# Will this change to a Trainium2 kernel pass its check?

The kernel runs 3 model parts in a row (gemma, jetmoe, whisper) on the 8 cores of one Trainium2 chip. It is written with Tile and Bass and kept as a source tree under src/, which a build step joins into one file. The check builds it, runs it in the instruction-level simulator with the race detector on, and compares the outputs with a reference. The source before the change passes.

## The change

~~~diff
--- a/src/common/plan.py
+++ b/src/common/plan.py
@@ -29,8 +29,8 @@
     "late": (180608, 3712),
     "keep": (184320, 23808),
 }
-DENSE = {"w": (0, 24576), "hid": (110592, 11264), "x": (57344, 16384)}
-WHISPER_LOADED = [(32768, 18880), (86208, 3904)]
+DENSE = {"w": (0, 24576), "hid": (110592, 11264), "x": (65728, 16384)}
+WHISPER_LOADED = [(32768, 32960), (86208, 3904)]
 WHISPER = {
     "remote": (0, 32768),
     "first": (32768, 57344),
--- a/src/jetmoe/down.py
+++ b/src/jetmoe/down.py
@@ -86,6 +86,7 @@
 def down_section(k, p):
     with k.sections.timed("down", cut_done(k, p)):
         down_pieces(k, p, range(0, COMPLETE[0] + 2))
+        k.tc.mark_branch_hint_location("overflow", "LikelyTaken")
         turn_ahead(k, p, 0)
         down_pieces(k, p, range(COMPLETE[0] + 2, COMPLETE[1] + 2))
         turn_ahead(k, p, 1)
--- a/src/jetmoe/order.py
+++ b/src/jetmoe/order.py
@@ -111,10 +111,11 @@
     down_section(k, p)
 def send_first(k):
     k.ahead_sent = [send_ahead(k, 0)]
+    k.ex.settle()
+    return k.nc.gpsimd.nop()
 def fallback(k):
-    k.ex.settle()
     flag = k.nc.values_load(k.flag[:], min_val=0, max_val=(N_CORES + 2) * E)
-    with k.tc.If(flag > 0, preferred_fallthrough_block=False, label="overflow"):
+    with k.tc.If(flag > 0, preferred_fallthrough_block=True, label="overflow"):
         recompute_dense(k)
 def handed(k, m, tokens):
     return turned_pairs(k, m, tokens)
--- a/src/schedule.py
+++ b/src/schedule.py
@@ -48,9 +48,10 @@
     jetmoe.load_routed(j, 3)
 def jetmoe_to_whisper(j, w):
     whisper.load(w)
-    jetmoe.send_first(j)
+    whisper.load_k(w, jetmoe.send_first(j))
     jetmoe.fallback(j)
+    whisper.open_exchange(w)
+    w.others = jetmoe.others(j, w.background, w.next_bank)
     whisper.take_input(w, j.ex, partial(jetmoe.handed, j), lambda: jetmoe.announce_ahead(j))
-    w.others = jetmoe.others(j, w.background, w.next_bank)
     w.drips += jetmoe.collections(j)
 
--- a/src/whisper/loads.py
+++ b/src/whisper/loads.py
@@ -19,7 +19,7 @@
     ins = k.ins
     heads, own = (2, [P, 5, 320]), [P, NK, CW]
     first, rest = vectors(k)
-    k.space.lay(k, "first", w_qkv=(3, own), mem=(NF, [P, D]), w_ck=heads, w_oO=[P, NC, CW], w_oC=[P, 2, CW])
+    k.space.lay(k, "first", w_qkv=(3, own), w_ck=heads, mem=(NF, [P, D]), w_oO=[P, NC, CW], w_oC=[P, 2, CW])
     k.space.lay(k, "first", w_cq=own, w_cv=heads)
     k.space.lay(k, "wide", w_coO=[P, NC, CW], w_coC=[64, 4, CW])
     memr = tiles_of(ins["mem"])
@@ -35,10 +35,10 @@
     w_cq = whole(k.w_cq, runs(ins["w_cq"], NK))
     k.stream.load("whisper_x", [*first, *w_qkv])
     k.stream.load("whisper_rows", rest)
-    k.k_loads = [mem[0], *halves(k.w_ck, wck), *mem[1:4], *w_o]
-    k.next_loads = [*mem[4:6], w_cq, *halves(k.w_cv, wcv)]
+    k.k_loads = [mem[0], *halves(k.w_ck, wck), *mem[1:3]]
+    k.next_loads = [mem[3], *w_o, *mem[4:6], w_cq, *halves(k.w_cv, wcv)]
 def load_k(k, after):
-    k.stream.load("whisper_k", k.k_loads, after=after, flight=IN_FLIGHT)
+    k.stream.load("whisper_k", k.k_loads, after=after)
 def load_next(k, after):
     k.stream.load("whisper_next", k.next_loads, after=after, flight=IN_FLIGHT)
 def load_late(k, after):
--- a/src/whisper/order.py
+++ b/src/whisper/order.py
@@ -40,51 +40,54 @@
     load_input(k)
     make_zeros(k, "first")
     constants(k)
+def open_exchange(k):
+    k.remote = remote_tiles(k)
+    k.ex = Exchange(k.net, [tile[:] for tile in k.remote], sends=19, lanes=1, stream="whisper", tally=True)
+    k.background = Background(k, kv_units(k), conflicts)
 def take_input(k, exchange, summands, announce):
     k.nc.scalar.preload_act_table_set("natural_log_exp_and_others")
+    for g in range(3):
+        k.others[f"turn{g}"]()
+    k.background.settle()
+    x = input_columns(k, exchange, summands, announce)
+    run(x, 1)
     k.lnA, out = feature_columns(k, k.rowsA, k.early_tile, "lnA", "columns")
     out()
-    fold_qkv(k, 0)
-    x = input_columns(k, exchange, summands, announce)
-    run(x, 1)
-    fold_qkv(k, 1)
     run(x)
-    fold_qkv(k, 2)
+    for i in range(3):
+        fold_qkv(k, i)
     k.fold_qkv.split()
-    k.remote = remote_tiles(k)
-    k.ex = Exchange(k.net, [tile[:] for tile in k.remote], sends=19, lanes=1, tally=True)
-    k.background = Background(k, kv_units(k), conflicts)
+    k.background.run("T00 T01 k_bias K00a")
     spread_qkv(k)
+    k.background.run("K01a K00b K01b")
 def self_attention(k):
     run, warm, others = k.background.run, partial(keep_warm, k), k.others
     project_qkv(k, 0)
-    load_k(k, k.mark["x"])
     project_qkv(k, 1)
+    load_next(k, k.mark["x"])
     more_constants(k)
     evacuate_qk(k)
     swap_c(k)
-    others["turn0"]()
     project_qkv(k, 2)
+    run("T10")
     self_transposes(k)
-    others["turn1"]()
+    run("T11")
     self_scores(k, 0)
     self_scores(k, 1)
     evacuate_v(k)
-    others["turn2"]()
-    run("T00 T01 k_bias K00a K01a")
-    warm(1, 0)
+    run("T20 K10 K11 T21")
     self_softmax(k, 0)
     self_softmax(k, 1)
     self_mix_transpose(k, (0, 1))
-    run("K00b K01b")
+    run("M0")
     self_mix(k, (0, 1))
     gather_mixO(k)
-    run("T10 T11 T20")
+    run("K20")
     self_transposes_c(k)
-    run("K10")
+    run("K21")
     self_scores(k, 2)
     self_softmax(k, 2)
-    run("K11")
+    run("T30 T31")
     self_mix_transpose(k, (2,))
     warm(1, 4)
     self_mix(k, (2,))
@@ -98,11 +101,10 @@
     run, others = k.background.run, k.others
     row_tables(k)
     late_constants(k)
-    run("own T21 M0 K20 K21 T30 T31")
+    run("own")
     k.background.settle()
     k.res1 = residual(k, k.xb, 4, 0, "res1")
     o_projection(k, lambda: run("K30"), lambda: run("norms"))
-    load_next(k, k.mark["o"])
     others["send2"]()
     run("K31 M2")
     others["add_ahead"]()
~~~

## Review

The memory plan is in src/common/plan.py. Which byte ranges do DENSE, WHISPER_LOADED and WHISPER hold before the change, and which other plans overlap them?

~~~text
$ cat -n src/common/plan.py | sed -n '1,70p'
1	from src.common.arena import check_apart
2	CONST = (210688, 1568)
3	GEMMA = {
4	    "h2": (0, 18432),
5	    "hid0": (18432, 18432),
6	    "hid1": (36864, 18432),
7	    "hid2": (55296, 18432),
8	    "hid3": (73728, 18432),
9	    "wo": (92160, 9216),
10	    "wr": (101376, 9216),
11	    "w0": (110592, 24576),
12	    "w1": (135168, 24576),
13	    "w2": (159744, 24576),
14	    "keep": (184320, 26368),
15	}
16	GEMMA_Y = (162176, 18432)
17	JETMOE = {
18	    "ring": (0, 90112),
19	    "hs_all": (90112, 11264),
20	    "s_ahead": (106496, 512),
21	    "mine2": (105472, 1024),
22	    "mine0": (159744, 1536),
23	    "xT": (110592, 16384),
24	    "recv": (126976, 8192),
25	    "rows": (135168, 8064),
26	    "ws": (143232, 11264),
27	    "early": (154496, 5248),
28	    "x": (162176, 18432),
29	    "late": (180608, 3712),
30	    "keep": (184320, 23808),
31	}
32	DENSE = {"w": (0, 24576), "hid": (110592, 11264), "x": (57344, 16384)}
33	WHISPER_LOADED = [(32768, 18880), (86208, 3904)]
34	WHISPER = {
35	    "remote": (0, 32768),
36	    "first": (32768, 57344),
37	    "memT": (90112, 15360),
38	    "late": (106496, 28672),
39	    "wide": (143232, 15744),
40	    "work": (180608, 22080),
41	    "x": (208128, 2560),
42	    "gain": (212256, 32),
43	}
44	WHISPER_EARLY = {"early": (110592, 16384)}
45	GEMMA_BANKS = {
46	    "xT": (0, 1, 6), "rot": 7, "k": 2, "v": 3, "q": (4, 5),
47	    "scores": 6, "turned": 1, "mix": 7,
48	    "gain": (2, 3), "y": (2, 3), "row_y": 1, "row_x": 1, "sum_y": 0, "sum_x": 6, "x1T": 0, "r2": 6,
49	    "w_gate": (4, 2), "w_up": (5, 3),
50	    "w_gate_piped": (0, 2, 4), "w_up_piped": (1, 3, 5),
51	    "y2": (6, 5), "row_z": (0, 0, 0, 1), "sum_z": (7, 2, 7, 0),
52	}
53	DOWN_BANKS = ((0, 3), (3, 3), (6, 3), (9, 3), (12, 2), (14, 2))
54	CUT_BANKS = ({"vector": 0, "scalar": 1}, {"vector": 2, "scalar": 3}, {"vector": 4, "scalar": 5})
55	AHEAD_BANKS = (((6, 0, 6, None),), ((7, 0, 2, None), (6, 2, 2, 0)), ((7, 0, 6, 1),))
56	WHISPER_BANKS = {
57	    "columns": 0, "qkv_rows": 1, "qkv_gb": (2, 3), "x_own": 6,
58	    "qk": 6, "v": 7, "qk_turned": 5, "qkc_turned": 7,
59	    "self_scores": (6, 5, 7), "self_P": 6, "self_mix": 5,
60	    "project": (5, 6), "gram": 7,
61	    "memT": (0, 1),
62	    "cq_rows": 0, "cq_gb": 5, "cq": 7, "cq_turned": 7, "cqc": 5,
63	    "scores": (0, 3), "P": (0, 1, 3, 4), "norm": 0, "mix": 2, "mix_c": 5,
64	    "up_gb": 4, "x2_turned": 7, "up": (0, 1, 2, 3, 4), "ln3": 6, "down": (7, 5, 0), "reduce": 4,
65	}
66	KV_BANKS = [2, 3, 4]
67	KV_BANKS_BESIDE_SCORES = [6, 7]
68	check_apart([JETMOE[r] for r in ("ws", "early", "late")], [GEMMA[r] for r in ("hid0", "h2", "wo")])
69	check_apart([WHISPER["x"], *WHISPER_LOADED], DENSE.values())
70	check_apart([JETMOE[r] for r in ("mine0", "mine2")], [*DENSE.values(), *(WHISPER[r] for r in WHISPER)])
~~~

The old plan has WHISPER_LOADED at 32768 to 51648 and 86208 to 90112, DENSE x at 57344, and "first" at 32768 to 90112, all inside the JETMOE ring of 0 to 90112. The plan lines do not show who runs when; the order is likely set in src/whisper/order.py. What stands in the old load, take_input and self_attention sections, and where are the exchange, the background units and the turn steps used?

~~~text
$ cat -n src/whisper/order.py | sed -n '1,80p'
1	from functools import partial
2	from src.common.arena import Space
3	from src.common.exchange import Exchange
4	from src.common.matmul import keep_warm, make_zeros
5	from src.common.plan import KV_BANKS_BESIDE_SCORES, WHISPER, WHISPER_BANKS, WHISPER_EARLY
6	from src.common.program import Layer
7	from src.common.steps import Background, run
8	from src.whisper.config import OFFSETS
9	from src.whisper.cross_attn import (
10	    cross_mix, cross_norm, cross_out, cross_scores, cross_softmax, cross_spread, cross_transpose, gather_cmix,
11	)
12	from src.whisper.cross_kv import conflicts, kv_units, swap_k, swap_v
13	from src.whisper.cross_query import (
14	    cross_q, cross_q_products, cross_q_tiles, cross_qc_tile, fold_cq, spread_cq, swap_cq,
15	)
16	from src.whisper.loads import load_input, load_k, load_late, load_next, own_gain
17	from src.whisper.mlp import exchange_partials, final_residual, fold_up, gather_output, mlp, reduce_columns
18	from src.whisper.plan import input_tiles, remote_tiles
19	from src.whisper.project import co_projection, input_columns, o_projection, residual
20	from src.whisper.self_attn import (
21	    evacuate_qk, evacuate_v, fold_qkv, gather_mixC, gather_mixO, project_qkv, self_mix, self_mix_transpose, self_scores,
22	    self_softmax, self_transposes, self_transposes_c, spread_qkv, swap_c,
23	)
24	from src.whisper.vectors import constants, feature_columns, late_constants, more_constants, row_tables
25	class Whisper(Layer):
26	    offsets = OFFSETS
27	    def __init__(self, program):
28	        super().__init__(program, "whisper", Space(program.arena, "whisper", WHISPER, WHISPER_BANKS))
29	        self.early_tile = partial(Space(program.arena, "whisper", WHISPER_EARLY, {}).tile, "early")
30	        self.work_tile = partial(self.tile, "work")
31	        self.mark = {}
32	        self.oT = None
33	        self.drips = []
34	def drip(k, n=1):
35	    for _ in range(min(n, len(k.drips))):
36	        k.drips.pop(0)()
37	def begin(k):
38	    own_gain(k)
39	def load(k):
40	    load_input(k)
41	    make_zeros(k, "first")
42	    constants(k)
43	def take_input(k, exchange, summands, announce):
44	    k.nc.scalar.preload_act_table_set("natural_log_exp_and_others")
45	    k.lnA, out = feature_columns(k, k.rowsA, k.early_tile, "lnA", "columns")
46	    out()
47	    fold_qkv(k, 0)
48	    x = input_columns(k, exchange, summands, announce)
49	    run(x, 1)
50	    fold_qkv(k, 1)
51	    run(x)
52	    fold_qkv(k, 2)
53	    k.fold_qkv.split()
54	    k.remote = remote_tiles(k)
55	    k.ex = Exchange(k.net, [tile[:] for tile in k.remote], sends=19, lanes=1, tally=True)
56	    k.background = Background(k, kv_units(k), conflicts)
57	    spread_qkv(k)
58	def self_attention(k):
59	    run, warm, others = k.background.run, partial(keep_warm, k), k.others
60	    project_qkv(k, 0)
61	    load_k(k, k.mark["x"])
62	    project_qkv(k, 1)
63	    more_constants(k)
64	    evacuate_qk(k)
65	    swap_c(k)
66	    others["turn0"]()
67	    project_qkv(k, 2)
68	    self_transposes(k)
69	    others["turn1"]()
70	    self_scores(k, 0)
71	    self_scores(k, 1)
72	    evacuate_v(k)
73	    others["turn2"]()
74	    run("T00 T01 k_bias K00a K01a")
75	    warm(1, 0)
76	    self_softmax(k, 0)
77	    self_softmax(k, 1)
78	    self_mix_transpose(k, (0, 1))
79	    run("K00b K01b")
80	    self_mix(k, (0, 1))
~~~

src/whisper/order.py shows the old load_k after k.mark["x"] in self_attention, the remote tiles laid in take_input, and the turns spread between steps. What do jetmoe others turn0 to turn2, send_rest and open_root use, as src/jetmoe/order.py lists them?

~~~text
$ cat -n src/jetmoe/order.py | sed -n '119,185p'
119	def handed(k, m, tokens):
120	    return turned_pairs(k, m, tokens)
121	def announce_ahead(k):
122	    k.ex.announce(k.ahead_sent[0])
123	def open_root(k):
124	    k.ex_root = Exchange(k.net, [k.y[:]], sends=N_GROUPS * (TB - 1) + 1, lanes=1, stream="root")
125	def others(k, background, bank):
126	    steps, rows = {}, {}
127	    def send_rest():
128	        k.ahead_sent.append(send_ahead(k, 1))
129	    def send(g):
130	        background.settle()
131	        rows[g] = send_rows(k, g)
132	    def send_shared_rows():
133	        rows["shared"] = shared_rows_exchange(k)
134	    def add(g):
135	        if g == 0:
136	            k.ex.announce(rows["shared"])
137	        k.ex.announce(rows[g])
138	        background.play(sum_rows(k, g, bank))
139	    def add_ahead():
140	        k.ex.announce(k.ahead_sent[1])
141	        background.play(sum_ahead(k, bank))
142	    for g in range(N_GROUPS):
143	        steps[f"turn{g}"] = lambda g=g: background.play(turn_rows(k, g, bank))
144	        steps[f"send{g}"], steps[f"add{g}"] = (lambda g=g: send(g)), (lambda g=g: add(g))
145	    steps.update(send_rest=send_rest, send_shared=send_shared_rows, add_ahead=add_ahead, done=k.ex.settle)
146	    return dict(steps, open_root=lambda: open_root(k))
147	def collections(k):
148	    parts = [lambda g=g, b=b: collect(k, g, b) for g in range(N_GROUPS) for b in range(1, TB)]
149	    return [lambda: collect_ahead(k), *parts]
150	def collected(k):
151	    k.ex_root.root_arrived([k.y[:]])
152	    look_back(k.nc, [k.y])
153	    return [lambda _, b=b: store(k, b) for b in range(TB)]
~~~

The turn functions are named by src/jetmoe/order.py but may lie in another file. Where are turn_rows, turned_pairs, send_ahead, recompute_dense, next_bank and kv_banks defined and used over src?

~~~text
$ grep -rnE 'turn_rows|turned_pairs|send_ahead|recompute_dense|next_bank|kv_banks|mark\[|k_loads|next_loads|IN_FLIGHT|def input_columns|def conflicts|def start_after|def counted' src
src/jetmoe/fallback.py:132:def recompute_dense(k):
src/jetmoe/order.py:9:    collect_ahead, fill_table, make_spread, send_ahead, send_shared, sum_ahead, turned_pairs, weigh_ahead,
src/jetmoe/order.py:11:from src.jetmoe.combine import collect, send_rows, store, sum_rows, turn_rows
src/jetmoe/order.py:17:from src.jetmoe.fallback import overflow_counts, overflow_flag, overflow_limits, recompute_dense
src/jetmoe/order.py:113:    k.ahead_sent = [send_ahead(k, 0)]
src/jetmoe/order.py:118:        recompute_dense(k)
src/jetmoe/order.py:120:    return turned_pairs(k, m, tokens)
src/jetmoe/order.py:128:        k.ahead_sent.append(send_ahead(k, 1))
src/jetmoe/order.py:143:        steps[f"turn{g}"] = lambda g=g: background.play(turn_rows(k, g, bank))
src/jetmoe/ahead.py:36:def send_ahead(k, i):
src/jetmoe/ahead.py:57:def turned_pairs(k, m, tokens):
src/jetmoe/combine.py:5:def turn_rows(k, g, bank):
src/whisper/cross_kv.py:8:def conflicts(pending, name):
src/whisper/cross_kv.py:15:    k.kv_banks = list(KV_BANKS)
src/whisper/cross_kv.py:17:        k.kv_banks.append(k.kv_banks.pop(0))
src/whisper/cross_kv.py:18:        return k.kv_banks[-1]
src/whisper/cross_kv.py:19:    k.next_bank = bank
src/whisper/config.py:14:IN_FLIGHT = 4
src/whisper/config.py:15:LATE_IN_FLIGHT = 5
src/whisper/mlp.py:114:    unordered(k.tc, own, k.mark["cleared"], "ordered through rstd")
src/whisper/order.py:61:    load_k(k, k.mark["x"])
src/whisper/order.py:105:    load_next(k, k.mark["o"])
src/whisper/order.py:132:    k.kv_banks[:] = KV_BANKS_BESIDE_SCORES
src/whisper/order.py:138:    load_late(k, k.mark["qc"])
src/whisper/order.py:173:    k.background.load_rest(k.mark["x2s"])
src/whisper/project.py:6:def input_columns(k, exchange, summands, announce):
src/whisper/project.py:71:    k.mark[name + "s"] = k.ex.last_send
src/whisper/vectors.py:30:    k.mark["cleared"] = k.nc.gpsimd.memset(k.OUT[:], 0.0)
src/whisper/cross_query.py:34:    k.mark["qc"] = multiply_out(k, "vector", k.QC[0:64, 2 * NB : 120], "cqc", [(k.cqc[:], picked)])
src/whisper/loads.py:4:from src.whisper.config import CW, D, IN_FLIGHT, LATE_IN_FLIGHT, NC, NF, NK, NM, UP
src/whisper/loads.py:38:    k.k_loads = [mem[0], *halves(k.w_ck, wck), *mem[1:4], *w_o]
src/whisper/loads.py:39:    k.next_loads = [*mem[4:6], w_cq, *halves(k.w_cv, wcv)]
src/whisper/loads.py:41:    k.stream.load("whisper_k", k.k_loads, after=after, flight=IN_FLIGHT)
src/whisper/loads.py:43:    k.stream.load("whisper_next", k.next_loads, after=after, flight=IN_FLIGHT)
src/whisper/loads.py:54:    k.stream.load("whisper_late", loads, after=after, flight=LATE_IN_FLIGHT)
src/schedule.py:54:    w.others = jetmoe.others(j, w.background, w.next_bank)
src/common/sections.py:9:    def counted(self, name, kind, n):
src/common/ordering.py:3:def start_after(tc, what, instruction):
~~~

Hazards: dense x against first, the banks of the turn units, stream order of two open exchanges, the hint inside a section. Which banks and tiles does src/jetmoe/combine.py turn_rows use?

~~~text
$ cat -n src/jetmoe/combine.py | sed -n '1,70p'
1	from src.common.base import BF16, P, SP, ts
2	from src.common.evacuate import copy
3	from src.common.matmul import accumulate, turn
4	from src.jetmoe.config import GROUPS, ROWS, TB
5	def turn_rows(k, g, bank):
6	    first, n = GROUPS[g]
7	    def unit(u):
8	        def products():
9	            ps = k.bank(bank(), [P, n, P], BF16)
10	            blocks = [k.yw[:, first + a, u].rearrange("p s r -> p (s r)") for a in range(n)]
11	            k.last = turn(k.nc, [ps[:, a, :] for a in range(n)], blocks, k.const.ident)
12	            rows = k.y_send[g][:, u, :].rearrange("p (n c) -> p n c", c=P)
13	            return lambda: copy(k.nc, "scalar" if u else "vector", rows, ps[:])
14	        return products
15	    return [unit(u) for u in range(2)]
16	def send_rows(k, g):
17	    pattern = "R (S r) u f -> S (R r) u f"
18	    return k.ex.scatter(k.y_recv[g][:], k.y_send[g][:], pattern, announce=False)
19	def sum_rows(k, g, bank):
20	    first, n = GROUPS[g]
21	    n_units = 1 if n <= 4 else 2
22	    def unit(i):
23	        def products():
24	            cols = ts(i, n * P // n_units)
25	            sx = k.sx[0 : k.pair.shape[0], :][:, first * P + cols.start : first * P + cols.stop]
26	            ps = k.bank(bank(), [k.pair.shape[1], cols.stop - cols.start])
27	            pairs = [(k.pair[:], sx)] + [(k.weigh[:, u, :], k.y_recv[g][:, u, cols]) for u in range(2)]
28	            k.last = accumulate(k.nc, ps[:], pairs)
29	            return lambda: copy(k.nc, "scalar" if i else "vector", k.mine[g][:, cols], ps[:])
30	        return products
31	    return [unit(i) for i in range(n_units)]
32	def collect(k, g, b):
33	    first, n = GROUPS[g]
34	    cols = slice(first * P, (first + n) * P)
35	    k.ex_root.root(
36	        lambda rank: [(k.y[ts(rank, ROWS), b, cols], k.mine[g][ts(b - 1, ROWS), :])], [k.y[:]], own=True, wait=False
37	    )
38	def store(k, b):
39	    for _, rank in k.net.peers.arms([SP]):
40	        if not rank:
41	            k.stream.store([(k.out[ts(b, P), :], k.y[:, b, :])])
~~~

The turn side alone does not decide it. The units run by the background come from src/whisper/cross_kv.py, as the imports show. Which tiles and banks do the T, k_bias and K units use?

~~~text
$ cat -n src/whisper/cross_kv.py | sed -n '1,80p'
1	from src.common.base import ALU, BF16, F32, P, ts
2	from src.common.evacuate import copy, shifted
3	from src.common.matmul import accumulate, turn
4	from src.common.plan import KV_BANKS
5	from src.whisper.config import HF, NF, NK
6	from src.whisper.vectors import vector_units
7	ON_ACT = (1, 2)
8	def conflicts(pending, name):
9	    return pending[0] == "T" and name[0] != "T" and pending[1] == name[1]
10	def kv_units(k):
11	    nc = k.nc
12	    k.space.lay(k, "memT", memT=[P, NK, HF])
13	    k.space.lay(k, "remote", kn=[P, 2 * HF], kco=[P, HF], vn=[P, NF, 320])
14	    k.space.lay(k, "remote", F32, b_ckf=[P, 3])
15	    k.kv_banks = list(KV_BANKS)
16	    def bank():
17	        k.kv_banks.append(k.kv_banks.pop(0))
18	        return k.kv_banks[-1]
19	    k.next_bank = bank
20	    def frames(f):
21	        return slice(128 * f, 128 * f + 128)
22	    def transpose(f, half):
23	        def unit():
24	            pt = k.bank("memT", [P, 5, 128], BF16, turn=half)
25	            blocks = [k.mem[f][:, 5 * half + a :: NK] for a in range(5)]
26	            k.last = turn(nc, [pt[:, a, :] for a in range(5)], blocks, k.const.ident)
27	            dst = k.memT[:, 5 * half : 5 * half + 5, frames(f)]
28	            return lambda: copy(nc, "scalar" if half or f in ON_ACT else "vector", dst, pt[:])
29	        return unit
30	    def k_heads(f, n):
31	        cell = {}
32	        dst, bias = k.kn[:, HF * n + 128 * f : HF * n + 128 * f + 128], k.b_ckf[:, n : n + 1]
33	        cols = slice(192 * n, 192 * n + 128)
34	        def multiply(half):
35	            pairs = [(k.w_ck[half][:, a, cols], k.memT[:, 5 * half + a, frames(f)]) for a in range(5)]
36	            k.last = accumulate(nc, cell["ps"][:], pairs, start=half == 0, stop=half == 1)
37	        def first():
38	            cell["ps"] = k.bank(bank(), [P, 128])
39	            multiply(0)
40	        def second():
41	            multiply(1)
42	            return lambda: shifted(nc, "scalar" if n or f in ON_ACT else "vector", dst, cell["ps"][:], bias)
43	        def whole():
44	            first()
45	            return second()
46	        return first, second, whole
47	    def k_middle(f):
48	        def unit():
49	            ps = k.bank(bank(), [P, 128])
50	            for a in range(NK):
51	                for b in range(2):
52	                    nc.tensor.matmul(
53	                        ps[ts(b, 64), :], lhsT=k.w_ck[a // 5][:, a % 5, 128:192], rhs=k.memT[:, a, frames(f + b)],
54	                        start=a == 0, stop=a == NK - 1,
55	                    )
56	            def out():
57	                for b in range(2):
58	                    shifted(nc, "scalar", k.kco[0:64, frames(f + b)], ps[ts(b, 64), :], k.b_ckf[ts(b, 64), 2:3])
59	            return out
60	        return unit
61	    def v_frames(f):
62	        cell = {}
63	        def multiply(half):
64	            pairs = [(k.memT[:, 5 * half + a, frames(f)], k.w_cv[half][:, a, :]) for a in range(5)]
65	            k.last = accumulate(nc, cell["ps"][:], pairs, start=half == 0, stop=half == 1)
66	        def first():
67	            cell["ps"] = k.bank(bank(), [P, 320])
68	            multiply(0)
69	        def second():
70	            ps = cell["ps"]
71	            multiply(1)
72	            return lambda: nc.vector.tensor_tensor(out=k.vn[:, f, :], in0=ps[:], in1=k.b_cvb[:], op=ALU.add)
73	        return [first, second]
74	    k_bias, norms, own, v_bias = vector_units(k, bank)
75	    units = dict(k_bias=k_bias, norms=norms, own=own, v_bias=v_bias)
76	    for f in range(NF):
77	        v = v_frames(f)
78	        for n in range(2):
79	            units[f"T{f}{n}"] = transpose(f, n)
80	            for part, unit in zip(("a", "b", ""), k_heads(f, n)):
~~~

Those lines show turns on banks 2, 3, 4 and T units in banks 0 and 1. k_bias now runs before more_constants. Which tiles do k_bias, own and more_constants in src/whisper/vectors.py need and create?

~~~text
$ cat -n src/whisper/vectors.py | sed -n '1,80p'
1	import concourse.bass as bass
2	from src.common.base import ALU, AX, F32, P
3	from src.common.constants import diagonal, select, up_to_diagonal
4	from src.common.evacuate import copy
5	from src.common.matmul import spread_row
6	from src.whisper.config import CW, NA, NB, NK, T, TC
7	def constants(k):
8	    nc = k.nc
9	    k.mask = k.tile("first", "mask", [T, T])
10	    up_to_diagonal(nc.gpsimd, k.mask[:])
11	    k.second = k.tile("first", "second", [1, 2])
12	    nc.vector.memset(k.second[:, 0:1], 0.0)
13	    nc.vector.memset(k.second[:, 1:2], 1.0)
14	    k.row_of = k.tile("first", "row_of", [2, 2, T])
15	    for n in range(2):
16	        nc.vector.tensor_copy(k.row_of[:, n, :], k.const.ident[0:2, n : n + 1].broadcast_to([2, T]))
17	    k.space.lay(k, "first", QA=[P, 120], QB=[P, 120], QC=[P, 120])
18	    for t in (k.QA, k.QB, k.QC):
19	        nc.vector.memset(t[:], 0.0)
20	def more_constants(k):
21	    nc = k.nc
22	    k.every16 = k.tile("first", "every16", [P, 16])
23	    with nc.allow_low_precision("sums of one 1 and zeros"):
24	        nc.vector.tensor_reduce(
25	            out=k.every16[:], in_=k.const.ident[:].rearrange("p (r s) -> p s r", s=16), axis=AX.X, op=ALU.add
26	        )
27	def late_constants(k):
28	    for t in (k.kco, k.kcr):
29	        k.nc.gpsimd.memset(t[64:128, :], 0.0)
30	    k.mark["cleared"] = k.nc.gpsimd.memset(k.OUT[:], 0.0)
31	def row_tables(k):
32	    pool = k.nc.gpsimd
33	    k.space.lay(k, "first", sel=[120, 2, 128], tok=[120, 2, T], tokC=[120, TC])
34	    pool.memset(k.sel[:], 1.0)
35	    pool.memset(k.tok[:], 0.0)
36	    pool.memset(k.tokC[:], 0.0)
37	    for j, n in enumerate((NA, NB)):
38	        select(pool, k.sel[:, j, 0:64], ALU.is_ge, 0.0, n - 1, -1, 0)
39	        select(pool, k.sel[:, j, 64:128], ALU.is_ge, 0.0, -n, 1, 0)
40	        cols = k.tok[:, j, 0:NA] if j == 0 else k.tok[:, j, NA:T]
41	        diagonal(pool, cols)
42	        diagonal(pool, cols, n)
43	    diagonal(pool, k.tokC[:], 2 * NB)
44	def feature_columns(k, rows, tile, name, bank):
45	    nc, n = k.nc, rows.shape[0]
46	    ps = k.bank(bank, [P, NK, n])
47	    for a in range(NK):
48	        nc.tensor.matmul(ps[:, a, :], lhsT=rows[:, a::NK], rhs=k.const.ident[:n, :n], start=True, stop=True)
49	    cols = tile(name, [P, NK, n])
50	    return cols, lambda: copy(nc, "vector", cols[:], ps[:])
51	def own_columns(k, m):
52	    return bass.ds(k.col0 + m, CW // 2, 2)
53	def vector_units(k, bank):
54	    nc = k.nc
55	    def k_bias():
56	        ps = k.bank(bank(), [P, 3])
57	        one = k.const.ones[0:1, 0:1]
58	        for n in range(2):
59	            nc.tensor.matmul(ps[:, n : n + 1], lhsT=k.b_ck[:, 192 * n : 192 * n + 128], rhs=one, start=True, stop=True)
60	        for lo in (0, 64):
61	            nc.tensor.matmul(ps[lo : lo + 64, 2:3], lhsT=k.b_ck[:, 128:192], rhs=one, start=True, stop=True)
62	        return lambda: copy(nc, "vector", k.b_ckf[:], ps[:])
63	    def norms():
64	        k.lnB, out = feature_columns(k, k.rowsB, k.work_tile, "lnB", bank())
65	        return out
66	    def own():
67	        ps = k.bank(bank(), [80, 2, 7])
68	        for m in range(2):
69	            nc.tensor.matmul(
70	                ps[:, m, 0:4], lhsT=k.rowsB[:, own_columns(k, m)], rhs=k.const.ident[:4, :4], start=True, stop=True
71	            )
72	            nc.tensor.matmul(ps[:, m, 4:7], lhsT=k.rowsO[:, m::2], rhs=k.const.ident[:3, :3], start=True, stop=True)
73	        k.own = k.tile("work", "own", [80, 2, 7], F32)
74	        return lambda: copy(nc, "vector", k.own[:], ps[:])
75	    def v_bias():
76	        ps = k.bank(bank(), [P, 320])
77	        spread_row(nc, ps[:], k.b_cv[:], k.const)
78	        k.b_cvb = k.tile("work", "b_cv_bc", [P, 320])
79	        return lambda: copy(nc, "scalar", k.b_cvb[:], ps[:])
80	    return k_bias, norms, own, v_bias
~~~

The k_bias question goes with spread_qkv, since T00, T01, k_bias and K00a now stand between the fold and the spread. Which banks and tiles do fold_qkv and spread_qkv in src/whisper/self_attn.py keep live across that gap?

~~~text
$ cat -n src/whisper/self_attn.py | sed -n '1,70p'
1	import concourse.bass as bass
2	from src.common.base import BF16, F32, P, ts
3	from src.common.evacuate import copy
4	from src.common.matmul import accumulate, multiply_out, turn, turn_out
5	from src.common.softmax import divide, exponentials, row_maximum
6	from src.whisper.config import CW, NK, SCALE, T
7	from src.whisper.fold import Fold
8	def fold_qkv(k, i):
9	    if i == 0:
10	        k.fold_qkv = Fold(k, "qkv", k.early_tile, k.w_qkv, k.b_qkv)
11	    k.fold_qkv.products(i, k.lnA[:], "qkv_rows")
12	def spread_qkv(k):
13	    k.fold_qkv.spread("qkv_gb")
14	def project_qkv(k, n):
15	    if n == 0:
16	        k.qk_ps = k.bank("qk", [T, 2, CW])
17	        k.v_ps = k.bank("v", [T, CW])
18	    ps = k.v_ps[:] if n == 2 else k.qk_ps[:, n, :]
19	    last = accumulate(k.nc, ps, [(k.X0[:, a, :], k.w_qkv[n][:, a, :]) for a in range(NK)])
20	    k.mark.setdefault("x", last)
21	def evacuate_qk(k):
22	    k.fold_qkv.moments(k.ST0[:])
23	    k.qk = k.tile("work", "qk", [T, 2, CW])
24	    k.fold_qkv.apply(k.qk[:].rearrange("t n c -> t (n c)"), k.qk_ps[:].rearrange("t n c -> t (n c)"), 0, 2)
25	def evacuate_v(k):
26	    k.v = k.early_tile("v", [T, CW])
27	    k.fold_qkv.apply(k.v[:], k.v_ps[:], 2, 1)
28	def swap_c(k):
29	    def moves(par):
30	        at = (128, 0)[par]
31	        return [(1, [(k.qkc_in[:, n, :], k.qk[:, n, at : at + 32])]) for n in range(2)]
32	    k.ex.pair(moves)
33	def self_transposes(k):
34	    k.qkT = k.early_tile("qkT", [P, 2, T])
35	    turn_out(k, "vector", k.qkT[:], "qk_turned", [k.qk[:, n, bass.ds(k.o_at, 128)] for n in range(2)])
36	def self_transposes_c(k):
37	    ptc = k.bank("qkc_turned", [64, 2, T], BF16)
38	    k.qkcT = k.tile("work", "qkcT", [64, 2, T])
39	    for n in range(2):
40	        blocks = [k.qk[:, n, bass.ds(k.c_at, 32)], k.qkc_in[:, n, :]]
41	        turn(k.nc, [ptc[0:32, n, :], ptc[32:64, n, :]], blocks, k.const.ident)
42	    copy(k.nc, "vector", k.qkcT[:], ptc[:])
43	def self_scores(k, h):
44	    if h == 0:
45	        k.s_ps = [k.bank("self_scores", [T, T], turn=n) for n in range(2)]
46	        k.s_mx, k.s_nm, k.s_sum, k.s_rl = (k.tile("work", n, [T, 3], F32) for n in ("s_mx", "s_nm", "s_sum", "s_rl"))
47	        k.sP = k.tile("work", "sP", [T, 3, T])
48	    if h == 2:
49	        k.s_ps.append(k.bank("self_scores", [T, T], turn=2))
50	        q, kk = k.qkcT[:, 0, :], k.qkcT[:, 1, :]
51	    else:
52	        q, kk = k.qkT[ts(h, 64), 0, :], k.qkT[ts(h, 64), 1, :]
53	    s, hh = k.s_ps[h][:], slice(h, h + 1)
54	    accumulate(k.nc, s, [(k.const.ident[:T, :T], k.mask[:]), (q, kk)])
55	    row_maximum(k.nc, k.s_mx[:, hh], k.s_nm[:, hh], s, SCALE)
56	def self_softmax(k, h):
57	    hh = slice(h, h + 1)
58	    exponentials(k.nc, k.sP[:, h, :], k.s_ps[h][:], k.s_nm[:, hh], k.s_sum[:, hh], SCALE)
59	    divide(k.nc, k.sP[:, h, :], k.s_sum[:, hh], k.s_rl[:, hh])
60	def self_mix_transpose(k, heads):
61	    k.sPT = k.tile("work", "sPT" + ("O" if len(heads) == 2 else "C"), [T, len(heads), T])
62	    turn_out(k, "vector", k.sPT[:], "self_P", [k.sP[:, h, :] for h in heads])
63	def self_mix(k, heads):
64	    nc = k.nc
65	    if len(heads) == 2:
66	        mo = k.bank("self_mix", [P, 2, T])
67	        for j in range(2):
68	            nc.tensor.matmul(
69	                mo[:, j, :], lhsT=k.v[:, bass.ds(k.o_at, 128)], rhs=k.sPT[:, j, :], start=True, stop=True
70	            )
~~~

k_bias needs b_ck, const.ones and b_ckf, not every16. With six turn units the rotation of three banks is back at 2, so k_bias takes bank 2 and K00a bank 3, left open until K00b. Which banks does Fold in src/whisper/fold.py take in products, split and spread, and when are they read?

~~~text
$ cat -n src/whisper/fold.py | sed -n '1,75p'
1	from src.common.base import ALU, F32, ts
2	from src.common.evacuate import copy, split_in_two
3	from src.common.matmul import accumulate
4	from src.common.norms import rsqrt_by_log, shared_moments, variance
5	from src.whisper.config import CW, EPS, NK, T
6	class Fold:
7	    def __init__(self, k, name, tile, weights, bias):
8	        self.k, self.name, self.tile, self.weights, self.bias = k, name, tile, weights, bias
9	        self.width = CW * len(weights)
10	    def products(self, i, gains, role):
11	        if i == 0:
12	            self.ps = self.k.bank(role, [2, self.width])
13	        pairs = [(gains[:, a, :], self.weights[i][:, a, :]) for a in range(NK)]
14	        pairs.append((self.k.second[:], self.bias[:, ts(i, CW)]))
15	        self.k.last = accumulate(self.k.nc, self.ps[:, ts(i, CW)], pairs)
16	    def split(self):
17	        rows = self.tile(self.name + "_rows", [2, self.width], F32)
18	        copy(self.k.nc, "vector", rows[:], self.ps[:])
19	        self.terms = self.tile(self.name + "_terms", [2, 2, self.width])
20	        split_in_two(self.k.nc, self.terms[:, 0, :], self.terms[:, 1, :], rows[:])
21	    def spread(self, role):
22	        k = self.k
23	        self.gb = self.tile(self.name + "_gb", [T, 2, self.width], F32)
24	        for n in range(2):
25	            ps = k.bank(role, [T, self.width], turn=n)
26	            accumulate(k.nc, ps[:], [(k.row_of[:, n, :], self.terms[:, part, :]) for part in range(2)])
27	            copy(k.nc, "scalar", self.gb[:, n, :], ps[:])
28	    def moments(self, shares):
29	        st = self.tile(self.name + "_tot", [T, 4], F32)
30	        self.nmean = shared_moments(self.k.nc, st, shares)
31	        self.rstd = self.tile(self.name + "_rstd", [T, 1], F32)[:]
32	        rsqrt_by_log(self.k.nc, self.rstd, variance(self.k.nc, st, EPS))
33	    def apply(self, out, ps, first, n):
34	        nc, cols = self.k.nc, slice(first * CW, (first + n) * CW)
35	        tmp = self.tile(f"{self.name}_tmp{first}", [T, n * CW], F32)
36	        nc.vector.scalar_tensor_tensor(
37	            out=tmp[:], in0=self.gb[:, 0, cols], scalar=self.nmean, in1=ps, op0=ALU.mult, op1=ALU.add
38	        )
39	        nc.vector.scalar_tensor_tensor(
40	            out=out, in0=tmp[:], scalar=self.rstd, in1=self.gb[:, 1, cols], op0=ALU.mult, op1=ALU.add
41	        )
~~~

Fold.spread takes qkv_gb banks 2 then 3, while K00a at bank 3 is continued by K00b after spread. A bank reused while its earlier tile has later accesses is decided by Tile. Which docs lines say what Tile does with overlapping offset tiles?

~~~text
$ grep -rnE 'offset=|overlap|same bytes|released tile|after (it|its) (is|was) (released|replaced)|another tile' docs
(library or docs, not printed)
~~~

How is the psum pool opened, and in which src lines do the scheduling mode and the number of groups stand?

~~~text
$ grep -rnE 'Arena\(|tile_pool|psum_pool|sbuf_pool|N_GROUPS =|manual_schedule|GROUPS =|raw_pool|address_pool|unordered\(' src
src/main.py:10:    with tc.sbuf_pool(name="sbuf", bufs=1) as sbuf, tc.psum_pool(name="psum", bufs=1) as psum:
src/jetmoe/config.py:32:GROUPS = ((0, 6), (6, 6), (12, 4))
src/jetmoe/config.py:33:N_GROUPS = len(GROUPS)
src/whisper/mlp.py:114:    unordered(k.tc, own, k.mark["cleared"], "ordered through rstd")
src/schedule.py:7:    with program.tc.manual_schedule():
src/common/program.py:10:        self.arena = Arena(sbuf, psum)
src/common/ordering.py:5:def unordered(tc, later, earlier, reason):
~~~

src/jetmoe/config.py lines 32 and 33 give three groups, so the six turn units return the rotation to bank 2. The docs grep pointed to docs/trainium-docs/programming-models/02-tile.md lines 48 to 64. What happens when an earlier tile is still used after a later overlapping tile's first write?

~~~text
$ cat -n docs/trainium-docs/programming-models/02-tile.md | sed -n '44,72p'
(library or docs, not printed)
~~~

For SBUF and PSUM tiles placed with offset=, the page says that writing one for the first time has to await the final use of every tile written before it on the same bytes. Bank 3 decides: K00a opens it, Fold.spread writes it, K00b comes later. Does the run of the changed kernel stop there?

## Verdict

1. The change runs six turn units first, then T00 T01 k_bias K00a, then spread_qkv, then K01a K00b K01b. It also loads earlier, moves settle, opens the exchange earlier and adds a hint.
2. Before: spread_qkv ended take_input, and K00a came later, in self_attention, so no K tile was open across the spread.
3. Bank rotation: kv_banks starts 2, 3, 4 (plan.py 66, cross_kv.py 15-18). turn_rows takes one bank per unit, two units (combine.py 9, 15) for three groups (config.py 32-33); six draws return it to 2. T units use banks 0 and 1. k_bias takes 2, K00a takes 3 and leaves its sum open (cross_kv.py 37-42).
4. Fold.spread writes qkv_gb banks 2, then 3 (fold.py 24-27, plan.py 57). Bank 3 is still used by K00b, issued after the spread.
5. For SBUF and PSUM tiles placed with offset=, 02-tile.md has the first write of one await the final use of every tile written before it on the same bytes. The spread's bank 3 matmul thus waits for K00b and its copy, while K00b stands behind it on the tensor engine under manual_schedule: a cycle.
6. Dense x at 65728 starts where the widened range ends, 32768 + 32960, and check_apart guards it (plan.py 69); likely safe. k_bias does not need every16. Still open: the hint inside the timed section, the earlier whisper exchange beside the open jetmoe one, and ring reuse by load_k; each weighed lower than the cycle.

Forecast: deadlock.

## The check

~~~text
tile_stack_gemma_jetmoe_whisper.py: 52 modules, 3332 lines
E   concourse.bass_interp.DeadlockException: Deadlock detected!
E   Tile whisper_qkv_gb_152_7837 (needed by I-7838, InstMatmult from src/common/matmul.py:6) is waiting for a slot of tag 'offset=6144 bytes=2048 bufs=1 align_bytes=32' of pool 'psum' (bufs=1); all of that tag's slots are held by whisper_3_150_7825.
E   If the tiles on a line above must be live at the same time, raise bufs= for their tag or give some of them another tag.
E   If tiles on the same bytes must be live at the same time, give one of them other bytes, for example with offset= or a larger ring window.
Core 0 deadlocked waiting for tile slot whisper_qkv_gb_152_7837 (space=PSUM, bytes=262144, tag=Some("offset=6144 bytes=2048 bufs=1 align_bytes=32_psum_98")) in I-7838
(cores stuck: [0]; every core's waits and its program are in check.log)
1 failed
~~~

## Finding the cause

The build stopped as traced: whisper_qkv_gb_152 waits for offset 6144, which is bank 3, held by whisper_3_150. The open point is a free bank for the spread's second half. Where over src/ is qkv_gb named, and is the role used by anything besides spread_qkv?

~~~text
$ grep -rnE 'qkv_gb|cq_gb|up_gb|\.spread\(' src
src/whisper/mlp.py:10:        k.upgb_ps = k.bank("up_gb", [P, NM, 2])
src/whisper/self_attn.py:13:    k.fold_qkv.spread("qkv_gb")
src/whisper/cross_query.py:12:    k.fold_cq.spread("cq_gb")
src/common/plan.py:57:    "columns": 0, "qkv_rows": 1, "qkv_gb": (2, 3), "x_own": 6,
src/common/plan.py:62:    "cq_rows": 0, "cq_gb": 5, "cq": 7, "cq_turned": 7, "cqc": 5,
src/common/plan.py:64:    "up_gb": 4, "x2_turned": 7, "up": (0, 1, 2, 3, 4), "ln3": 6, "down": (7, 5, 0), "reduce": 4,
~~~

What does check.log print for whisper_3_150 and the gb tiles 151 and 152, and does it name another holder?

~~~text
$ grep -rnE 'whisper_3_150|whisper_qkv_gb_15|whisper_4_1|whisper_2_1' check.log
20218:Core 0 deadlocked waiting for tile slot whisper_qkv_gb_152_7837 (space=PSUM, bytes=262144, tag=Some("offset=6144 bytes=2048 bufs=1 align_bytes=32_psum_98")) in instruction I-7838
33398:E   Tile whisper_qkv_gb_152_7837 (needed by I-7838, InstMatmult from src/common/matmul.py:6) is waiting for a slot of tag 'offset=6144 bytes=2048 bufs=1 align_bytes=32' of pool 'psum' (bufs=1); all of that tag's slots are held by whisper_3_150_7825.
~~~

The names of the K units are built past line 80 of src/whisper/cross_kv.py: which lines register K00a and K00b and share one tile?

~~~text
$ grep -rnE 'units\[|cell\[' src/whisper/cross_kv.py
36:            k.last = accumulate(nc, cell["ps"][:], pairs, start=half == 0, stop=half == 1)
38:            cell["ps"] = k.bank(bank(), [P, 128])
42:            return lambda: shifted(nc, "scalar" if n or f in ON_ACT else "vector", dst, cell["ps"][:], bias)
65:            k.last = accumulate(nc, cell["ps"][:], pairs, start=half == 0, stop=half == 1)
67:            cell["ps"] = k.bank(bank(), [P, 320])
70:            ps = cell["ps"]
79:            units[f"T{f}{n}"] = transpose(f, n)
81:                units[f"K{f}{n}{part}"] = unit
82:            units[f"V{f}{n}"] = v[n]
84:            units[f"M{f}"] = k_middle(f)
~~~

What is the exact text of take_input in the changed src/whisper/order.py?

~~~text
$ cat -n src/whisper/order.py | sed -n '39,100p'
39	def load(k):
40	    load_input(k)
41	    make_zeros(k, "first")
42	    constants(k)
43	def open_exchange(k):
44	    k.remote = remote_tiles(k)
45	    k.ex = Exchange(k.net, [tile[:] for tile in k.remote], sends=19, lanes=1, stream="whisper", tally=True)
46	    k.background = Background(k, kv_units(k), conflicts)
47	def take_input(k, exchange, summands, announce):
48	    k.nc.scalar.preload_act_table_set("natural_log_exp_and_others")
49	    for g in range(3):
50	        k.others[f"turn{g}"]()
51	    k.background.settle()
52	    x = input_columns(k, exchange, summands, announce)
53	    run(x, 1)
54	    k.lnA, out = feature_columns(k, k.rowsA, k.early_tile, "lnA", "columns")
55	    out()
56	    run(x)
57	    for i in range(3):
58	        fold_qkv(k, i)
59	    k.fold_qkv.split()
60	    k.background.run("T00 T01 k_bias K00a")
61	    spread_qkv(k)
62	    k.background.run("K01a K00b K01b")
63	def self_attention(k):
64	    run, warm, others = k.background.run, partial(keep_warm, k), k.others
65	    project_qkv(k, 0)
66	    project_qkv(k, 1)
67	    load_next(k, k.mark["x"])
68	    more_constants(k)
69	    evacuate_qk(k)
70	    swap_c(k)
71	    project_qkv(k, 2)
72	    run("T10")
73	    self_transposes(k)
74	    run("T11")
75	    self_scores(k, 0)
76	    self_scores(k, 1)
77	    evacuate_v(k)
78	    run("T20 K10 K11 T21")
79	    self_softmax(k, 0)
80	    self_softmax(k, 1)
81	    self_mix_transpose(k, (0, 1))
82	    run("M0")
83	    self_mix(k, (0, 1))
84	    gather_mixO(k)
85	    run("K20")
86	    self_transposes_c(k)
87	    run("K21")
88	    self_scores(k, 2)
89	    self_softmax(k, 2)
90	    run("T30 T31")
91	    self_mix_transpose(k, (2,))
92	    warm(1, 4)
93	    self_mix(k, (2,))
94	    gather_mixC(k)
95	    others["open_root"]()
96	    others["send_rest"]()
97	    others["send_shared"]()
98	    others["send0"]()
99	    others["send1"]()
100	def self_output(k):
~~~

The role qkv_gb is named in plan.py 57 and self_attn.py 13. The log shows one holder of offset 6144, whisper_3_150, and cross_kv.py 81 registers K00a and K00b under one cell; order.py 60-62 give the order. Does a move of the second spread half to bank 4 let the build and the run pass?

The build names whisper_qkv_gb_152 at offset 6144, bank 3 of 2048 bytes, held by whisper_3_150. The changed take_input (order.py 60) runs k_bias and K00a before spread_qkv. Six turn units leave the rotation 2, 3, 4 at its start, so k_bias takes bank 2 and K00a bank 3 (cross_kv.py 38). K00b, which ends that sum, and its copy come at order.py 62. Fold.spread at line 61 takes qkv_gb banks 2 and 3. Bank 2 is released by the k_bias copy, bank 3 is not, so the first matmul of the spread's second half waits for a release that stands behind it. The line of the change that set it off is the run of K00a ahead of spread_qkv. Bank 4 is free there: its last user, the sixth turn, is copied out by settle at order.py 51, and K01a takes it after the spread.

~~~diff
--- a/src/common/plan.py
+++ b/src/common/plan.py
@@ -54,7 +54,7 @@
 CUT_BANKS = ({"vector": 0, "scalar": 1}, {"vector": 2, "scalar": 3}, {"vector": 4, "scalar": 5})
 AHEAD_BANKS = (((6, 0, 6, None),), ((7, 0, 2, None), (6, 2, 2, 0)), ((7, 0, 6, 1),))
 WHISPER_BANKS = {
-    "columns": 0, "qkv_rows": 1, "qkv_gb": (2, 3), "x_own": 6,
+    "columns": 0, "qkv_rows": 1, "qkv_gb": (2, 4), "x_own": 6,
     "qk": 6, "v": 7, "qk_turned": 5, "qkc_turned": 7,
     "self_scores": (6, 5, 7), "self_P": 6, "self_mix": 5,
     "project": (5, 6), "gram": 7,
~~~

The build should get past the spread, since K00a keeps bank 3 and K01a waits in bank 4 only for the scalar copy of the spread. The run likely passes; the points still open are the hint and the earlier exchange and loads.

~~~text
tile_stack_gemma_jetmoe_whisper.py: 52 modules, 3332 lines
Relative error of output 0 in the simulator: 7.891e-03
Relative error of output 1 in the simulator: 8.938e-03
Relative error of output 2 in the simulator: 9.926e-03
1 passed
~~~

## Why

In src/whisper/order.py the change runs K00a before spread_qkv and K00b after it. Six turn units bring the rotation of banks 2, 3 and 4 back to its start, so k_bias takes bank 2 and K00a bank 3. Fold.spread then writes qkv_gb in banks 2 and 3. Bank 2 is free once k_bias is copied out, but the sum in bank 3 is finished by K00b, written behind the spread on the tensor engine under manual_schedule. The build stopped with whisper_qkv_gb_152 waiting for offset 6144, held by whisper_3_150. With only the qkv_gb banks changed, to 2 and 4, the check passed.

To carry away: the build failed where the spread wrote the bank of a K sum still open, and held where no K sum was open in the spread's banks.

Read before the verdict: src/common/plan.py:1-70, src/whisper/order.py:1-80, src/jetmoe/order.py:119-185, src/jetmoe/combine.py:1-70, src/whisper/cross_kv.py:1-80, src/whisper/vectors.py:1-80, src/whisper/self_attn.py:1-70, src/whisper/fold.py:1-75, docs/trainium-docs/programming-models/02-tile.md:44-72.
